# Will this change to a Trainium2 kernel pass its check?

The kernel runs 3 model parts in a row (falcon3, mt5d, qwen306) on the 8 cores of one Trainium2 chip. It is written with Tile and Bass and kept as a source tree under src/, which a build step joins into one file. The check builds it, runs it in the instruction-level simulator with the race detector on, and compares the outputs with a reference. The source before the change passes.

## The change

~~~diff
--- a/src/common/weave.py
+++ b/src/common/weave.py
@@ -4,7 +4,7 @@
 OPS = {"short": 0.22, "qwen306": 0.25, "qwen306b": 0.25, "whole": 0.45, "keys": 0.45, "reduce_a": 0.4, "reduce_b": 0.4}
 class Weaver:
     def __init__(self, env, order=None, known=None):
-        self.known, self.met = known or {}, {}
+        self.known, self.met, self.kept = known or {}, {}, set()
         self.env, self.now, self.step, self.events, self.banks = env, 0.0, 0, {}, {}
         self.replay, self.order, self.log, self.born = order, [], [], 0
         self.free = {"vector": 0.0, "scalar": 0.0}
@@ -12,6 +12,12 @@
         assert name not in self.events, name
         self.events[name] = None
         self._raised.append((name, delay))
+    def keep(self, bank):
+        self.kept.add(bank)
+        self.banks[bank] = float("inf")
+    def give(self, bank):
+        self.kept.discard(bank)
+        self.banks[bank] = self.now
     def spawn(self, generator):
         self._spawned.append(generator)
     def ready_at(self, task):
@@ -78,7 +84,7 @@
             task["steps"] += 1
             through = self.now + said[1] + self.delay(task)
             task["at"] = self.now if len(said) > 2 else through
-            if held is not None and held.startswith("bank:"):
+            if held is not None and held.startswith("bank:") and held not in self.kept:
                 self.banks[held] = through
         place = live.index(task)
         live[place:place] = [self.new(task["name"] + "+", generator) for generator in self._spawned]
--- a/src/mt5d/attention.py
+++ b/src/mt5d/attention.py
@@ -138,10 +138,15 @@
     take_queries(env, b, q)
     yield 0, 0.4
     yield "memory"
+    if b.split:
+        yield "bank:5"
+        env.weaver.keep("bank:5")
     parts = scores(env, b, sb["m_kc"], c.S, banks[:2])
     yield 1.0 + 0.2 * b.slots, 0.1
     stat, p = sb[f"m_stat_{s_}"], [sb[f"m_pc_{s_}{i}"] for i in range(b.slots)]
     yield from softmax(env, [(p[i][:], part, stat[:, 3 + i, :]) for i, part in enumerate(parts)], c.S)
+    if b.split:
+        env.weaver.give("bank:5")
     yield from mixed(env, b, 1, p, [sb["m_vc"][:, k, :] for k in range(c.SK)], banks)
     yield "loaded:m_wco1"
     yield from projected(env, b, 1, "m_wco", sb[f"m_x1_{s_}"], sb[f"m_x2_{s_}"][:], "mt5d_g_m", banks)
--- a/src/qwen306/cache.py
+++ b/src/qwen306/cache.py
@@ -21,9 +21,10 @@
     cos, sin = gains.of(env, "qwen306_cos"), gains.of(env, "qwen306_sin")
     nc.vector.tensor_scalar(sb["q_rot"][:], sb["q_rot"][:], sin, None, ALU.mult)
     nc.vector.scalar_tensor_tensor(sb["q_rope"][:], sb["ident32"][:], cos, sb["q_rot"][:], ALU.mult, ALU.add)
-def keys(env, bank):
+def keys(env, banks):
     nc, sb = env.nc, env.sb
     for b in range(c.B):
+        bank = banks[b % 2]
         yield f"loaded:q_kn{b // 4}"
         yield f"bank:{bank}"
         ps = env.ps.tile([128, c.ST, 128], BF16, bank, "kT")
@@ -36,6 +37,6 @@
         def empty():
             return copy(kT[:, b % 8, :], ps[:].rearrange("p s e -> p (s e)"))
         env.pipeline.run(engine, ps, [kn, sb["ident"]], [kT], fill, empty)
-        yield 4 * 0.07, 0.7
-    env.weaver.signal("keys")
+        yield 4 * 0.07, 0.7, "beside"
+    env.weaver.signal("keys", 0.7)
 
--- a/src/schedule.py
+++ b/src/schedule.py
@@ -33,7 +33,7 @@
     yield "sent:m0_s"
     yield "loaded:q_kn0"
     cache.rope_matrix(env)
-    yield from cache.keys(env, 2)
+    yield from cache.keys(env, (2, 5))
 def opens(env):
     yield "sent:m0_s"
     pairs = [("m0_w", "m_mixall0_w"), ("m1_s", "m_mixall1_s"), ("m1_w", "m_mixall1_w"), ("m2_s", "m_yall_s")]
@@ -76,10 +76,10 @@
         ("qwen306b", q_tasks.second_half(env, 6)),
         ("down_a1", ffn.down_part(env, a, 1, lambda env: env.weaver.signal("shares_a"))),
         ("down_b1", ffn.down_part(env, b, 1, lambda env: env.weaver.signal("shares_b"))),
+        ("keys", keys(env)),
         ("fold2", q_tasks.fold_gains(env, "sent:m0_w")),
         ("reduce_a", output.reduce(env, a)),
         ("memory", memory.task(env, 2, 5)),
-        ("keys", keys(env)),
         ("reduce_b", output.reduce(env, b)),
         ("store_a", output.store(env, a)),
         ("store_b", output.store(env, b)),
~~~

## Review

The diff adds keep and give to the Weaver in src/common/weave.py and lets the keys task alternate between banks 2 and 5. The Weaver, from the first hunk, is read up to line 80: how does a task acquire a bank, and what do the times in self.banks and the third element of a yield decide?

~~~text
$ cat -n src/common/weave.py | sed -n '1,80p'
1	from src.common.pe import warm
2	PATIENCE = 1.3
3	OP = 0.3
4	OPS = {"short": 0.22, "qwen306": 0.25, "qwen306b": 0.25, "whole": 0.45, "keys": 0.45, "reduce_a": 0.4, "reduce_b": 0.4}
5	class Weaver:
6	    def __init__(self, env, order=None, known=None):
7	        self.known, self.met = known or {}, {}
8	        self.env, self.now, self.step, self.events, self.banks = env, 0.0, 0, {}, {}
9	        self.replay, self.order, self.log, self.born = order, [], [], 0
10	        self.free = {"vector": 0.0, "scalar": 0.0}
11	    def signal(self, name, delay=0.0):
12	        assert name not in self.events, name
13	        self.events[name] = None
14	        self._raised.append((name, delay))
15	    def spawn(self, generator):
16	        self._spawned.append(generator)
17	    def ready_at(self, task):
18	        at, need = task["at"], task["need"]
19	        if need is not None and need.startswith("bank:"):
20	            at = max(at, self.banks.get(need, 0.0))
21	        elif need is not None:
22	            when = self.events.get(need)
23	            at = float("inf") if when is None else max(at, when)
24	        return at
25	    def may_run(self, task, soon):
26	        pe = self.known.get((task["name"], task["steps"]), task["pe"])
27	        return task["name"] in self.urgent or self.now + pe <= soon + PATIENCE
28	    def new(self, name, generator):
29	        self.born += 1
30	        return dict(id=self.born, name=name, gen=generator, at=self.now, need=None, pe=0.0, steps=0)
31	    def choose(self, live):
32	        while True:
33	            soon = min((self.ready_at(t) for t in live if t["name"] in self.urgent), default=float("inf"))
34	            ready = [t for t in live if self.ready_at(t) <= self.now and self.may_run(t, soon)]
35	            if ready:
36	                return ready[0]
37	            at = min(self.ready_at(t) for t in live if self.ready_at(t) > self.now)
38	            assert at < float("inf"), f"tasks wait for ever: {[(t['name'], t['need']) for t in live]}"
39	            if self.warm[0] <= self.now <= min(at - 0.5, self.warm[1]) and self.banks.get("bank:2", 0.0) <= self.now:
40	                return None
41	            self.now = at
42	    def delay(self, task):
43	        if task["pe"] > 3.0:
44	            return 0.0
45	        late, op = 0.0, OPS.get(task["name"], OP)
46	        for engine, count in self.env.counts(self.step).items():
47	            start = max(self.now, self.free[engine])
48	            self.free[engine] = start + count * op
49	            late = max(late, start - self.now)
50	        return late
51	    def run(self, tasks, urgent, warm_times):
52	        self.urgent, self.warm = urgent, warm_times
53	        live = [self.new(name, gen) for name, gen in tasks]
54	        while live:
55	            if self.replay:
56	                task = next((t for t in live if t["id"] == self.replay[len(self.order)]), None)
57	            else:
58	                task = self.choose(live)
59	            self.order.append(task and task["id"])
60	            if task is None:
61	                warm(self.env, 1, 2)
62	                self.now += 0.45
63	                continue
64	            self.advance(live, task)
65	    def advance(self, live, task):
66	        held, task["need"], self._raised, self._spawned = task["need"], None, [], []
67	        self.step += 1
68	        self.env.begin(self.step)
69	        begun = self.now
70	        said = next(task["gen"], None)
71	        done = said is None
72	        said = said or (0.0, 0.0)
73	        if isinstance(said, str):
74	            task["need"] = said
75	        else:
76	            self.now += said[0]
77	            self.met[task["name"], task["steps"]] = task["pe"] = said[0]
78	            task["steps"] += 1
79	            through = self.now + said[1] + self.delay(task)
80	            task["at"] = self.now if len(said) > 2 else through
~~~

The lines, together with the third hunk of the diff, showed that a task acquires a bank by yielding its name, that ready_at compares the time in self.banks, that a following numeric yield sets that time, and that a third element lets the task resume at self.now. The attention hunk keeps bank:5 around scores. Which banks do scores, softmax and mixed take there?

~~~text
$ cat -n src/mt5d/attention.py | sed -n '95,165p'
95	    yield cost(3 * n, b.w), 0
96	def projected(env, b, i, w, x, out, gain, banks):
97	    nc, sb, row = env.nc, env.sb, gains.of(env, gain)
98	    yield f"m{i}_{b.name}"
99	    if i == 0:
100	        for arrived in (("m_mostgot", "m_restgot", "m_mixall0_s"), ("m_mixall1_s", "m_mixall0_w"))[b.split]:
101	            env.stream.wait_for(arrived)
102	        env.stream.open(f"burst{int(b.split)}")
103	    mix = sb[f"m_mixall{i}_{b.name}"][:].rearrange("p (g h) (m t) -> p g m h t", h=2, m=2)
104	    halves = 2 if b.split else 1
105	    for j, (lo, hi) in enumerate(b.groups):
106	        y = env.ps.tile([128, hi - lo, b.n], F32, banks[j], "o")
107	        for d in range(lo, hi):
108	            cols = slice(d * 128, (d + 1) * 128)
109	            target = y[:, d - lo, :].rearrange("p (h t) -> p h t", h=halves)
110	            mm_group(nc, target, [(sb[f"{w}{m}"][:, g, cols], mix[:, g, m, 0:halves]) for m in range(2) for g in range(c.G)])
111	            yield cost(8, b.n), 0, "beside"
112	        nc.vector.tensor_tensor(out[:, lo:hi, :], y[:], x[:, lo:hi, :], ALU.add)
113	        squares(env, b, out[:, lo:hi, :], tiles=slice(lo, hi))
114	        gained = row[:, lo:hi].unsqueeze(2).to_broadcast([128, hi - lo, b.n])
115	        nc.vector.tensor_tensor(sb[f"m_h_{b.name}"][:, lo:hi, :], out[:, lo:hi, :], gained, ALU.mult)
116	    yield 0, 0.5 + 0.003 * b.n
117	def self_attention(env, b, banks):
118	    sb, s_ = env.sb, b.name
119	    yield "folded:m_wv"
120	    yield from project_self(env, b, banks)
121	    parts = scores(env, b, sb[f"m_k_{s_}"], b.n, banks[:2])
122	    yield cost(3, b.n), 0.1
123	    neg, stat, mask = (sb[f"{name}_{s_}"] for name in ("m_neg", "m_stat", "m_mask"))
124	    p = [sb[f"m_ps_{s_}{i}"] for i in range(b.slots)]
125	    window = env.ds((1 - env.half_dve) * b.w, b.n) if b.split else slice(0, b.n)
126	    work = [(p[i][:, 0 : b.n], part, stat[:, i, :], neg[:, i, :]) for i, part in enumerate(parts)]
127	    yield from masked_softmax(env, work, mask[:, window], b.n, sb[f"m_r_{s_}"][0 : b.width, :])
128	    yield from mixed(env, b, 0, p, [sb[f"m_v_{s_}"][:, i, :] for i in range(len(b.tiles))], banks)
129	    yield "loaded:m_wo1"
130	    yield from projected(env, b, 0, "m_wo", sb[b.x0], sb[f"m_x1_{s_}"][:], "mt5d_g_c", banks)
131	def cross_attention(env, b, banks):
132	    sb, s_ = env.sb, b.name
133	    yield "loaded:m_wcq"
134	    q, sums = with_sums(env, b, banks[2], b.w, "q")
135	    query_groups(env, b, "m_wcq", sb[f"m_h_{s_}"], q)
136	    inverse_rms(env, b, sums)
137	    yield cost(12, b.w) + cost(6, b.n), 0.7
138	    take_queries(env, b, q)
139	    yield 0, 0.4
140	    yield "memory"
141	    parts = scores(env, b, sb["m_kc"], c.S, banks[:2])
142	    yield 1.0 + 0.2 * b.slots, 0.1
143	    stat, p = sb[f"m_stat_{s_}"], [sb[f"m_pc_{s_}{i}"] for i in range(b.slots)]
144	    yield from softmax(env, [(p[i][:], part, stat[:, 3 + i, :]) for i, part in enumerate(parts)], c.S)
145	    yield from mixed(env, b, 1, p, [sb["m_vc"][:, k, :] for k in range(c.SK)], banks)
146	    yield "loaded:m_wco1"
147	    yield from projected(env, b, 1, "m_wco", sb[f"m_x1_{s_}"], sb[f"m_x2_{s_}"][:], "mt5d_g_m", banks)
~~~

The Weaver lines left open what scores does with its banks, and the attention hunk calls scores, softmax and mixed by name. The file is read from its head: in which PSUM banks does scores place its parts?

~~~text
$ cat -n src/mt5d/attention.py | sed -n '1,80p'
1	from concourse import mybir
2	from src.common import exchange, gains
3	from src.common.arena import BF16, F32
4	from src.common.norm import inverse
5	from src.common.pe import cool_cost as cost
6	from src.common.pe import mm_group, transpose
7	from src.common.softmax import masked_softmax, softmax
8	from src.mt5d import config as c
9	ALU = mybir.AluOpType
10	ACT = mybir.ActivationFunctionType
11	def squares(env, b, x, tiles=slice(None)):
12	    env.nc.scalar.activation(env.sb[f"m_sq_{b.name}"][:, tiles, :], x, ACT.Square)
13	def with_sums(env, b, bank, n, name):
14	    tile = env.ps.tile([128, 2 if b.sums else 3, n], F32, bank, name)
15	    sums = env.ps.tile([128, b.n], F32, b.sums, "norm")[:] if b.sums else tile[:, 2, :]
16	    return tile[:, 0:2, :], sums
17	def inverse_rms(env, b, sums):
18	    inverse(env, env.sb[f"m_r_{b.name}"][:], sums, env.sb[f"m_sq_{b.name}"], c.K, c.D)
19	def query_groups(env, b, w, x, out):
20	    own = env.ds(env.half_pe * b.w, b.w) if b.split else slice(0, b.n)
21	    for m, at in enumerate(c.TILES):
22	        mm_group(env.nc, out[:, m, :], [(env.sb[w][:, k, at : at + 128], x[:, k, own]) for k in range(c.K)])
23	def take_queries(env, b, ps):
24	    own = env.ds(env.half_dve * b.w, b.w) if b.split else slice(0, b.n)
25	    row = env.sb[f"m_r_{b.name}"][:, own].unsqueeze(1).to_broadcast([128, 2, b.w])
26	    env.nc.vector.scalar_tensor_tensor(env.sb[f"m_q_{b.name}"][:, :, 0 : b.w], ps, c.SCALE, row, ALU.mult, ALU.mult)
27	def project_self(env, b, banks):
28	    nc, sb = env.nc, env.sb
29	    x, r = sb[b.x0], sb[f"m_r_{b.name}"]
30	    q, sums = with_sums(env, b, banks[0], b.w, "q")
31	    query_groups(env, b, "m_wq", x, q)
32	    inverse_rms(env, b, sums)
33	    yield cost(12, b.w) + cost(6, b.n), 0, "beside"
34	    k = env.ps.tile([128, 2, b.n], F32, banks[1], "k")
35	    for m, at in enumerate(c.TILES):
36	        mm_group(nc, k[:, m, :], [(sb["m_wk"][:, j, at : at + 128], x[:, j, :]) for j in range(c.K)])
37	    yield cost(12, b.n), 0, "beside"
38	    take_queries(env, b, q)
39	    nc.vector.tensor_tensor(sb[f"m_k_{b.name}"][:], k[:], r[:].unsqueeze(1).to_broadcast([128, 2, b.n]), ALU.mult)
40	    pv = env.ps.tile([128, 2, c.HW], F32, banks[2], "v")
41	    for i, (t, n) in enumerate(b.tiles):
42	        mm_group(nc, pv[0:n, i, :], [(x[:, j, t : t + n], sb["m_wv"][:, j, :]) for j in range(c.K)])
43	        nc.scalar.copy(sb[f"m_v_{b.name}"][0:n, i, :], pv[0:n, i, :])
44	    yield cost(6 * len(b.tiles), c.HW), 0.4
45	def scores(env, b, keys, n, banks):
46	    views = {}
47	    if b.slots == 1:
48	        tile = env.ps.tile([128, n], F32, banks[0], "s")
49	        views[0], starts, of = tile, (0, 0, 0), (0, 0, 0)
50	    else:
51	        views[0] = env.ps.tile([b.w, n], F32, banks[0], "s")
52	        views[1] = env.ps.tile([b.w, 2 * n], F32, banks[1], "s")
53	        starts, of = (0, 0, n), (0, 1, 1)
54	    for h, (tile, at) in enumerate(c.HEADS):
55	        _, row, rows = b.rows[h]
56	        q, lo, hi = env.sb[f"m_q_{b.name}"][at : at + 64, tile, 0:rows], starts[h], starts[h] + n
57	        cuts = [lo] + [x for x in (512, 1024) if lo < x < hi] + [hi]
58	        for x, y in zip(cuts, cuts[1:]):
59	            out = views[of[h]][row : row + rows, x:y]
60	            env.nc.tensor.matmul(out, lhsT=q, rhs=keys[at : at + 64, tile, x - lo : y - lo], start=True, stop=True)
61	    return [views[of[s]][:, starts[s] : starts[s] + n] for s in range(b.slots)]
62	def mixed(env, b, i, p, v, banks):
63	    nc, sb = env.nc, env.sb
64	    n, pts = len(v), [sb[f"m_pt_{b.name}{slot}"] for slot in range(b.slots)]
65	    for slot in range(b.slots):
66	        pt = env.ps.tile([128, n, 128], BF16, banks[slot % 2], "pt")
67	        engine, copy = ((nc.vector, nc.vector.tensor_copy), (nc.scalar, nc.scalar.copy))[slot % 2]
68	        def fill():
69	            for k in range(n):
70	                last = transpose(env, pt[:, k, 0 : b.width], p[slot][:, k * 128 : (k + 1) * 128], rows=b.width)
71	            return last
72	        def empty():
73	            return copy(pts[slot][:, 0:n, :], pt[:, :, 0 : b.width])
74	        env.pipeline.run(engine, pt, [p[slot], sb["ident"]], [pts[slot]], fill, empty)
75	    yield b.slots * (0.05 + 0.06 * n), 0.3 + 0.07 * n
76	    mix = env.ps.tile([128, 3, 128], F32, banks[2], "mix")
77	    for h, (tile, _) in enumerate(c.HEADS):
78	        if b.slots == 1 and h == 1:
79	            continue
80	        slot, row, rows = b.rows[h]
~~~

The lines showed that with any number of slots but one scores puts a tile of n columns at banks[0] and one of 2*n columns at banks[1], cut at 512 and 1024, so several banks may be covered; b.split and the bank numbers were not shown. The last two hunks lie in src/schedule.py: which banks does each task there receive?

~~~text
$ cat -n src/schedule.py | sed -n '1,80p'
1	from src.common import consts, env as environment, exchange, gains
2	from src.falcon3 import config as f
3	from src.falcon3 import ffn, output
4	from src.falcon3 import plan as f_plan
5	from src.falcon3 import tasks as f_tasks
6	from src.mt5d import config as m
7	from src.mt5d import memory, prepare
8	from src.mt5d import plan as m_plan
9	from src.mt5d import tasks as m_tasks
10	from src.qwen306 import cache
11	from src.qwen306 import plan as q_plan
12	from src.qwen306 import tasks as q_tasks
13	URGENT = ("front", "project0", "hidden_a", "most", "rest", "short", "whole", "qwen306", "qwen306b")
14	DECLARED = ("f_mixall0", "f_mixall1", "f_xall0", "f_xall1")
15	def all_bufs():
16	    return consts.bufs() + gains.bufs() + f_plan.bufs() + m_plan.bufs() + q_plan.bufs()
17	def early(env):
18	    for b in m.BLOCKS.values():
19	        prepare.mask(env, b)
20	    cache.prepare(env)
21	def first_block(env):
22	    yield "hidden_a"
23	    parts = [((name, f"m_{name}all"), (f"got:{name}", f"m_{name}got")) for name, _ in m.PARTS]
24	    exchange.open(env, ("first", "m_firstall"), *parts[0], *parts[1], ("m0_s", "m_mixall0_s"))
25	    def send(env):
26	        m_tasks.send_first(env)
27	        m_tasks.send_part(env, 0)
28	    yield from ffn.down_part(env, f.BLOCKS[0], 0, send)
29	def second_block(env):
30	    yield from ffn.down_part(env, f.BLOCKS[1], 0, lambda env: m_tasks.send_part(env, 1))
31	    env.weaver.signal("sent:rest")
32	def keys(env):
33	    yield "sent:m0_s"
34	    yield "loaded:q_kn0"
35	    cache.rope_matrix(env)
36	    yield from cache.keys(env, 2)
37	def opens(env):
38	    yield "sent:m0_s"
39	    pairs = [("m0_w", "m_mixall0_w"), ("m1_s", "m_mixall1_s"), ("m1_w", "m_mixall1_w"), ("m2_s", "m_yall_s")]
40	    for b in f.BLOCKS:
41	        exchange.clear(env, f"f_y0all_{b.name}")
42	        pairs += [(f"y0s_{b.name}", f"f_yall_{b.name}"), (f"y0g_{b.name}", f"f_y0all_{b.name}")]
43	    exchange.open(env, *pairs)
44	    yield "sent:m1_s"
45	    exchange.open(env, ("q0", "q_recv0"), ("q1", "q_recv1"), ("m2_w", "m_yall_w"), ("m3_w", "m_y1all_w"))
46	def last_loads(env):
47	    for i, (event, arrived) in enumerate((("m2_s", "m_yall_s"), ("m1_w", "m_mixall1_w"))):
48	        yield event
49	        env.stream.wait_for(arrived)
50	        env.stream.open(f"burst{2 + i}")
51	def play(env):
52	    m_plan.window_loads(env)
53	    f_plan.loads(env)
54	    m_plan.loads(env)
55	    q_plan.loads(env)
56	    a, b = f.BLOCKS
57	    env.weaver.run([
58	        ("front", f_tasks.front(env, early)),
59	        ("opens", opens(env)),
60	        ("loads", last_loads(env)),
61	        ("spread", output.spread(env, (a, b), ("sent:m0_w", "sent:m1_s"))),
62	        ("fold", m_tasks.fold_gains(env, "sent:rest")),
63	        ("project0", f_tasks.project(env, 0)),
64	        ("hidden_a", ffn.hidden_part(env, a, 0)),
65	        ("project1", f_tasks.project(env, 1)),
66	        ("hidden_b", ffn.hidden_part(env, b, 0, grain=8)),
67	        ("hidden_a2", ffn.hidden_part(env, a, 1, grain=8)),
68	        ("hidden_b2", ffn.hidden_part(env, b, 1, grain=8)),
69	        ("down_a", first_block(env)),
70	        ("down_b", second_block(env)),
71	        ("most", m_tasks.add_part(env, 0, 5)),
72	        ("rest", m_tasks.add_part(env, 1, 5)),
73	        ("short", m_tasks.short(env, (6, 7, 6))),
74	        ("qwen306", q_tasks.chain(env, 6)),
75	        ("whole", m_tasks.block(env, m.BLOCKS["w"], (0, 3, 1))),
76	        ("qwen306b", q_tasks.second_half(env, 6)),
77	        ("down_a1", ffn.down_part(env, a, 1, lambda env: env.weaver.signal("shares_a"))),
78	        ("down_b1", ffn.down_part(env, b, 1, lambda env: env.weaver.signal("shares_b"))),
79	        ("fold2", q_tasks.fold_gains(env, "sent:m0_w")),
80	        ("reduce_a", output.reduce(env, a)),
~~~

The attention lines place tiles through env.ps.tile with a bank argument, and src/mt5d/attention.py imports its types from src/common/arena.py. How does that file turn a bank number into an address?

~~~text
$ cat -n src/common/arena.py | sed -n '1,80p'
1	from concourse import mybir
2	SBUF_BYTES = 207 * 1024
3	BANK = 2048
4	F32, BF16 = mybir.dt.float32, mybir.dt.bfloat16
5	WIDTH = {F32: 4, BF16: 2}
6	class Buf:
7	    def __init__(self, name, shape, dtype):
8	        self.name, self.shape, self.dtype = name, list(shape), dtype
9	        size = WIDTH[dtype]
10	        for n in shape[1:]:
11	            size *= n
12	        self.bytes = -(-size // 32) * 32
13	        self.offset = self.first = self.last = self.since = self.until = self.margin = None
14	def solve(bufs, slack=0.0):
15	    placed = []
16	    def apart(a, b):
17	        first, then = (a, b) if a.last < b.first else (b, a)
18	        margin = first.margin if first.margin > 5 else first.margin * slack
19	        return first.last < then.first and first.until + margin <= then.since
20	    for b in sorted(bufs, key=lambda b: (-b.bytes, b.first)):
21	        at = 0
22	        for o in sorted((o for o in placed if not apart(o, b)), key=lambda o: o.offset):
23	            if at + b.bytes <= o.offset:
24	                break
25	            at = max(at, o.offset + o.bytes)
26	        b.offset = at
27	        placed.append(b)
28	    return max(b.offset + b.bytes for b in placed)
29	def place(bufs, spans, clock, lent, loaded):
30	    used = [b for b in bufs if b.name in spans]
31	    for b in used:
32	        b.first, b.last = spans[b.name]
33	        b.since, b.until = clock[b.first], clock[b.last]
34	        b.margin = 12.0 if b.name in lent else 3.0
35	        if b.name in loaded:
36	            b.margin = 0.0
37	    for slack in (1.5, 1.0, 0.6, 0.3, 0.0):
38	        if solve(used, slack) <= SBUF_BYTES:
39	            return {b.name: b for b in used}
40	    raise AssertionError(f"SBUF plan needs {solve(used)} of {SBUF_BYTES} bytes")
41	class Arena:
42	    def __init__(self, pool, plan):
43	        self.pool, self.plan, self.tiles = pool, plan, {}
44	    def __getitem__(self, name):
45	        if name not in self.tiles:
46	            b = self.plan[name]
47	            self.tiles[name] = self.pool.tile(b.shape, b.dtype, name=name, offset=b.offset)
48	        return self.tiles[name]
49	class Banks:
50	    def __init__(self, pool):
51	        self.pool, self.count = pool, 0
52	    def tile(self, shape, dtype, bank, name="ps"):
53	        self.count += 1
54	        return self.pool.tile(list(shape), dtype, name=f"{name}_{self.count}", offset=bank * BANK)
~~~

The attention lines use b.split, b.slots, b.w and b.sums without their values, and the diff uses bank:5 as a literal. A grep over the whole of src asks: which tasks yield a bank name, who reads or writes the banks table, and where is slots set?

~~~text
$ grep -rnE 'bank:|\.banks|split=|split:|slots|^S\b|^S,|S, |ST =|SK\b.*=|sums=|Weaver\(' src
src/qwen306/config.py:1:B, D, HEAD, FFN, PAST = 16, 1024, 128, 3072, 512
src/qwen306/config.py:6:ST = PAST // 128
src/qwen306/cache.py:28:        yield f"bank:{bank}"
src/common/weave.py:8:        self.env, self.now, self.step, self.events, self.banks = env, 0.0, 0, {}, {}
src/common/weave.py:19:        if need is not None and need.startswith("bank:"):
src/common/weave.py:20:            at = max(at, self.banks.get(need, 0.0))
src/common/weave.py:39:            if self.warm[0] <= self.now <= min(at - 0.5, self.warm[1]) and self.banks.get("bank:2", 0.0) <= self.now:
src/common/weave.py:81:            if held is not None and held.startswith("bank:"):
src/common/weave.py:82:                self.banks[held] = through
src/common/env.py:3:from src.common.exchange import GROUPS, Exchanges
src/common/env.py:11:        self.weaver = Weaver(self, order, known)
src/common/env.py:48:        with tc.collective(replica_groups=GROUPS, shared_outs=free, sems=sems) as cc:
src/mt5d/config.py:9:SK = S // 128
src/mt5d/config.py:14:        self.slots = 1 + rows[-1][0]
src/mt5d/config.py:15:        self.width = 128 if self.slots == 1 else w
src/mt5d/plan.py:34:            Buf(f"m_neg_{s}", [rows, b.slots, n], F32),
src/mt5d/plan.py:46:        for i in range(b.slots):
src/mt5d/memory.py:10:        yield f"bank:{bank}"
src/mt5d/memory.py:23:            yield f"bank:{bank}"
src/mt5d/memory.py:32:        yield f"bank:{bank}"
src/mt5d/attention.py:47:    if b.slots == 1:
src/mt5d/attention.py:61:    return [views[of[s]][:, starts[s] : starts[s] + n] for s in range(b.slots)]
src/mt5d/attention.py:64:    n, pts = len(v), [sb[f"m_pt_{b.name}{slot}"] for slot in range(b.slots)]
src/mt5d/attention.py:65:    for slot in range(b.slots):
src/mt5d/attention.py:75:    yield b.slots * (0.05 + 0.06 * n), 0.3 + 0.07 * n
src/mt5d/attention.py:78:        if b.slots == 1 and h == 1:
src/mt5d/attention.py:81:        cols = slice(0, 128) if b.slots == 1 and h == 0 else slice(row, row + rows)
src/mt5d/attention.py:87:    if b.slots == 1:
src/mt5d/attention.py:124:    p = [sb[f"m_ps_{s_}{i}"] for i in range(b.slots)]
src/mt5d/attention.py:141:    parts = scores(env, b, sb["m_kc"], c.S, banks[:2])
src/mt5d/attention.py:142:    yield 1.0 + 0.2 * b.slots, 0.1
src/mt5d/attention.py:143:    stat, p = sb[f"m_stat_{s_}"], [sb[f"m_pc_{s_}{i}"] for i in range(b.slots)]
src/mt5d/ffn.py:35:        if b.split:
src/mt5d/ffn.py:42:    if b.split:
src/mt5d/prepare.py:16:    for i in range(b.slots):
src/falcon3/config.py:12:        self.name, self.half, self.banks, self.t0, self.n = name, half, banks, half * H, H
src/falcon3/output.py:18:        yield "bank:2"
src/falcon3/ffn.py:16:    yield "bank:2"
src/falcon3/ffn.py:26:    ps = env.ps.tile([128, 4, b.n], F32, b.banks[i % 2], "gu")
src/falcon3/ffn.py:82:        yield from down(env, b, 8 * part + 4 * i, 4, b.banks[i])
~~~

The lines showed whole on banks (0, 3, 1), memory on 2 and 5, most and rest on 5, and Banks.tile placing by bank*2048 with no check of its own. Open hazard: a tile of keys in bank 5 meeting scores, memory, most, rest or a falcon3 tile. Where is each tile placed, over which banks, in the whole source?

~~~text
$ grep -rnE 'ps\.tile\(|BLOCKS = |BLOCKS\b.*Block\(|Block\(|^D, |^K, |S = |self\.split|, S\b.*=|pipeline|\.rows, self|urgent' src
src/qwen306/config.py:8:COLS = PAST + B
src/qwen306/attention.py:16:    ps = env.ps.tile([128, 512], F32, bank, "qkv")
src/qwen306/attention.py:27:    sums = env.ps.tile([128, 48], F32, bank + 1, "sums")
src/qwen306/attention.py:34:    turned = env.ps.tile([128, 48], F32, bank, "turned")
src/qwen306/attention.py:46:    s = env.ps.tile([128, 1024], F32, bank, "s")
src/qwen306/attention.py:60:    pt = env.ps.tile([128, 5, 128], BF16, bank, "pt")
src/qwen306/attention.py:68:    mix = env.ps.tile([128, 4, 16, 2], F32, bank + 1, "mix")
src/qwen306/cache.py:29:        ps = env.ps.tile([128, c.ST, 128], BF16, bank, "kT")
src/qwen306/cache.py:38:        env.pipeline.run(engine, ps, [kn, sb["ident"]], [kT], fill, empty)
src/qwen306/blocks.py:15:    y = env.ps.tile([128, c.K, c.B], F32, bank, "y")
src/qwen306/blocks.py:34:    gu = env.ps.tile([128, 7, c.B], F32, bank, "gu")
src/qwen306/blocks.py:47:    y = env.ps.tile([128, c.K, c.B], F32, bank, "y")
src/qwen306/blocks.py:61:        rows = env.ps.tile([c.B, 4, 128], BF16, bank + 1 - i, "out")
src/common/arena.py:2:SBUF_BYTES = 207 * 1024
src/common/gains.py:3:ROWS = (
src/common/gains.py:21:    ps = env.ps.tile([128, TOTAL], BF16, bank, "gains")
src/common/stream.py:33:        tiles = [self.env.sb[name] for name in sent] + self.env.pipeline.latest()
src/common/weave.py:4:OPS = {"short": 0.22, "qwen306": 0.25, "qwen306b": 0.25, "whole": 0.45, "keys": 0.45, "reduce_a": 0.4, "reduce_b": 0.4}
src/common/weave.py:27:        return task["name"] in self.urgent or self.now + pe <= soon + PATIENCE
src/common/weave.py:33:            soon = min((self.ready_at(t) for t in live if t["name"] in self.urgent), default=float("inf"))
src/common/weave.py:51:    def run(self, tasks, urgent, warm_times):
src/common/weave.py:52:        self.urgent, self.warm = urgent, warm_times
src/common/consts.py:4:EPS = 1.0e-6
src/common/env.py:4:from src.common.pipeline import Pipeline
src/common/env.py:13:        self.pipeline = Pipeline(self)
src/common/exchange.py:4:GROUPS = [list(range(8))]
src/common/exchange.py:5:ARMS = 128
src/common/exchange.py:62:    ps = env.ps.tile([rows, cols], F32, bank, name)
src/common/pe.py:14:    ps = env.ps.tile([128, 512], F32, bank, "warm")
src/common/shards.py:2:PAIRS = ("core_a", "core_b")
src/common/pipeline.py:1:PAIRS = 4
src/mt5d/config.py:1:D, HEAD, FFN, S = 768, 64, 2048, 640
src/mt5d/config.py:5:TILES = (0, 64)
src/mt5d/config.py:6:HEADS = ((0, 0), (0, 64), (1, 64))
src/mt5d/config.py:12:        self.name, self.n, self.w, self.rows, self.x0 = name, n, w, rows, x0
src/mt5d/config.py:13:        self.split = w < n
src/mt5d/config.py:19:        self.sums = 4 if self.split else None
src/mt5d/config.py:20:        self.groups = ((0, 2), (2, 4), (4, 6)) if self.split else ((0, 6),)
src/mt5d/config.py:21:PARTS = (("most", 128), ("rest", 64))
src/mt5d/config.py:22:BLOCKS = {
(78 lines in all)
~~~

The schedule lines showed that tasks wait on signals, and the changed keys task now signals keys with a delay of 0.7 and yields beside. The arena lines did not show what orders overlapping tiles. A grep for signals asks: who waits for keys, memory and the other events that bound the time of bank 5?

~~~text
$ grep -rnE 'signal\(|yield "|yield f"' src
src/schedule.py:22:    yield "hidden_a"
src/schedule.py:31:    env.weaver.signal("sent:rest")
src/schedule.py:33:    yield "sent:m0_s"
src/schedule.py:34:    yield "loaded:q_kn0"
src/schedule.py:38:    yield "sent:m0_s"
src/schedule.py:44:    yield "sent:m1_s"
src/schedule.py:77:        ("down_a1", ffn.down_part(env, a, 1, lambda env: env.weaver.signal("shares_a"))),
src/schedule.py:78:        ("down_b1", ffn.down_part(env, b, 1, lambda env: env.weaver.signal("shares_b"))),
src/qwen306/attention.py:15:    yield "folded:q_wv"
src/qwen306/attention.py:59:    yield "loaded:q_v3"
src/qwen306/cache.py:27:        yield f"loaded:q_kn{b // 4}"
src/qwen306/cache.py:28:        yield f"bank:{bank}"
src/qwen306/cache.py:40:    env.weaver.signal("keys")
src/qwen306/blocks.py:14:    yield "loaded:q_wo"
src/qwen306/blocks.py:20:    env.weaver.signal("q0", 4.0)
src/qwen306/blocks.py:24:    yield "q0"
src/qwen306/blocks.py:33:    yield "loaded:q_wu1"
src/qwen306/blocks.py:46:    yield "loaded:q_wd1"
src/qwen306/blocks.py:53:    env.weaver.signal("q1", 6.0)
src/qwen306/blocks.py:57:    yield "q1"
src/qwen306/tasks.py:11:        yield f"loaded:{w}"
src/qwen306/tasks.py:14:        env.weaver.signal(f"folded:{w}")
src/qwen306/tasks.py:24:    yield "m2_s"
src/qwen306/tasks.py:28:    yield "keys"
src/common/weave.py:11:    def signal(self, name, delay=0.0):
src/mt5d/memory.py:6:    yield "attended"
src/mt5d/memory.py:8:        yield f"loaded:m_mem{s // 3}"
src/mt5d/memory.py:10:        yield f"bank:{bank}"
src/mt5d/memory.py:19:    yield "loaded:m_wck"
src/mt5d/memory.py:23:            yield f"bank:{bank}"
src/mt5d/memory.py:29:    yield "loaded:m_wcv"
src/mt5d/memory.py:32:        yield f"bank:{bank}"
src/mt5d/memory.py:38:    env.weaver.signal("memory", 0.5)
src/mt5d/attention.py:93:    env.weaver.signal(f"m{i}_{b.name}", 5.0 if b.split else 4.0)
src/mt5d/attention.py:94:    env.weaver.signal(f"sent:m{i}_{b.name}")
src/mt5d/attention.py:98:    yield f"m{i}_{b.name}"
src/mt5d/attention.py:119:    yield "folded:m_wv"
src/mt5d/attention.py:129:    yield "loaded:m_wo1"
src/mt5d/attention.py:133:    yield "loaded:m_wcq"
src/mt5d/attention.py:140:    yield "memory"
(79 lines in all)
~~~

The greps showed S = 640, so the second scores tile of whole covers 2*640*4 = 5120 bytes from bank 3, into bank 5, and keys is awaited at src/qwen306/tasks.py:28; the listing was cut at 40 lines. In src/common/pipeline.py, which keys calls: how are fill, empty and reuse of a bank ordered?

~~~text
$ cat -n src/common/pipeline.py | sed -n '1,75p'
1	PAIRS = 4
2	class Pipeline:
3	    def __init__(self, env):
4	        self.env, self.count = env, 0
5	        self.last = {}
6	        self.ring = [[env.tc.alloc_semaphore(f"pipe{i}_{end}") for end in ("full", "empty")] for i in range(PAIRS)]
7	    def run(self, engine, psum, reads, writes, fill, empty):
8	        full, done = self.ring[self.count % PAIRS]
9	        self.last[self.count % PAIRS] = [reads[0], *writes]
10	        self.count += 1
11	        with self.env.tc.tile_critical(done={(full, 1): list(reads), (done, 1): [psum, *writes]}):
12	            fill().then_inc(full, 1)
13	            engine.wait_ge(full, 1)
14	            empty().then_inc(done, 1)
15	    def latest(self):
16	        return [tile for tiles in self.last.values() for tile in tiles]
~~~

The pair of greps left open whether keys drops its bank before its next tile, and the diff changes the loop of cache.keys. Which engine empties each tile of keys, and what does the loop write?

~~~text
$ cat -n src/qwen306/cache.py | sed -n '1,42p'
1	from concourse import mybir
2	from src.common import consts, gains
3	from src.common.arena import BF16
4	from src.common.pe import transpose
5	from src.qwen306 import config as c
6	ALU = mybir.AluOpType
7	def prepare(env):
8	    nc, sb = env.nc, env.sb
9	    rot = sb["q_rot"][:]
10	    consts.diagonal(nc, rot, 128, -1.0, ahead=-64)
11	    nc.gpsimd.affine_select(out=rot, in_=rot, pattern=[[-1, 128]], compare_op=ALU.not_equal, fill=1.0, base=64, channel_multiplier=1)
12	    nc.gpsimd.memset(sb["q_maskT"][:], 0.0)
13	    nc.gpsimd.affine_select(
14	        out=sb["q_maskT"][:], in_=sb["q_maskT"][:], pattern=[[-4, 4], [-1, 16], [0, 2]],
15	        compare_op=ALU.is_equal, fill=consts.OFF, base=0, channel_multiplier=1,
16	    )
17	    nc.gpsimd.memset(sb["q_qb"][:], 0.0)
18	    nc.gpsimd.memset(sb["q_qf"][:], 0.0)
19	def rope_matrix(env):
20	    nc, sb = env.nc, env.sb
21	    cos, sin = gains.of(env, "qwen306_cos"), gains.of(env, "qwen306_sin")
22	    nc.vector.tensor_scalar(sb["q_rot"][:], sb["q_rot"][:], sin, None, ALU.mult)
23	    nc.vector.scalar_tensor_tensor(sb["q_rope"][:], sb["ident32"][:], cos, sb["q_rot"][:], ALU.mult, ALU.add)
24	def keys(env, bank):
25	    nc, sb = env.nc, env.sb
26	    for b in range(c.B):
27	        yield f"loaded:q_kn{b // 4}"
28	        yield f"bank:{bank}"
29	        ps = env.ps.tile([128, c.ST, 128], BF16, bank, "kT")
30	        kn, kT = sb[f"q_kn{b // 4}"], sb[f"q_kT{b // 8}"]
31	        engine, copy = ((nc.vector, nc.vector.tensor_copy), (nc.scalar, nc.scalar.copy))[b % 2]
32	        def fill():
33	            for s in range(c.ST):
34	                last = transpose(env, ps[:, s, :], kn[:, b % 4, s, :])
35	            return last
36	        def empty():
37	            return copy(kT[:, b % 8, :], ps[:].rearrange("p s e -> p (s e)"))
38	        env.pipeline.run(engine, ps, [kn, sb["ident"]], [kT], fill, empty)
39	        yield 4 * 0.07, 0.7
40	    env.weaver.signal("keys")
~~~

The earlier listing of PSUM tiles stopped at 40 lines before the falcon3 and remaining mt5d files. The open hazard of bank 5 needs them: which tiles does src/falcon3 place, with which bank numbers?

~~~text
$ grep -rnE 'ps\.tile\(|Block\(|"[abws]":|banks = |bank, |, bank\)|, banks\)|banks\[|dict\(' src/falcon3
src/falcon3/config.py:11:    def __init__(self, name, half, banks):
src/falcon3/config.py:13:BLOCKS = (Block("a", 0, (3, 4)), Block("b", 1, (0, 1)))
src/falcon3/output.py:19:        ps = env.ps.tile([b.n, 128], F32, 2, "y0")
src/falcon3/attention.py:8:    s = env.ps.tile([128, keys], F32, 4 + h, "s")
src/falcon3/attention.py:14:    pt = env.ps.tile([128, h + 1, 128], BF16, 6, "pt")
src/falcon3/attention.py:20:    mix = env.ps.tile([128, 2, 128], F32, 7, "mix")
src/falcon3/ffn.py:17:    ps = env.ps.tile([128, c.H], F32, 2, "r")
src/falcon3/ffn.py:26:    ps = env.ps.tile([128, 4, b.n], F32, b.banks[i % 2], "gu")
src/falcon3/ffn.py:41:def down(env, b, lo, n, bank):
src/falcon3/ffn.py:45:    ps = env.ps.tile([128, n, b.n], F32, bank, "down")
src/falcon3/ffn.py:82:        yield from down(env, b, 8 * part + 4 * i, 4, b.banks[i])
src/falcon3/qkv.py:7:    lo, hi = (env.ps.tile([128, 2, c.T], F32, b, "qk") for b in range(2))
src/falcon3/qkv.py:8:    return lo, hi, [env.ps.tile([128, c.T], F32, 2 + h, "v") for h in range(2)]
src/falcon3/prep.py:20:    cs = env.ps.tile([128, 2, c.T], BF16, 4, "cs")
src/falcon3/prep.py:27:    rb = env.ps.tile([128, c.T], F32, 5, "rb")
src/falcon3/prep.py:36:    ps = env.ps.tile([128, 4, 2, 2, 64], BF16, 6 + g % 2, "xt")
src/falcon3/prep.py:51:    ps = env.ps.tile([128, 2, c.T], BF16, 6, "xown")
src/falcon3/oproj.py:10:    y = [env.ps.tile([128, c.H + m], F32, 2 * m + h, "o") for m in range(2)]
~~~

The grep answered for falcon3: its Blocks use banks 3, 4 and 0, 1. Pipeline.run showed that fill and empty of keys are issued in one step, with psum and writes released on a ring of PAIRS = 4 semaphore pairs. Still open: do most, rest and memory hold a bank 5 tile over a yield, so that keys could take it?

~~~text
$ grep -rnE '[( ,{]bank[,)}]|add_part|[( ]ps[],)[]|yield [0-9c]|exchange\.[a-z]+\(' src/mt5d
src/mt5d/memory.py:4:def task(env, bank, second):
src/mt5d/memory.py:9:        bank, second = second, bank
src/mt5d/memory.py:10:        yield f"bank:{bank}"
src/mt5d/memory.py:11:        ps = env.ps.tile([128, c.K, 128], BF16, bank, "memT")
src/mt5d/memory.py:15:                last = transpose(env, ps[:, k, :], mem[:, s % 3, k * 128 : (k + 1) * 128])
src/mt5d/memory.py:17:        out(env, s % 2, ps, [mem, sb["ident"]], memT, memT[:, :, s * 128 : (s + 1) * 128], ps[:], fill)
src/mt5d/memory.py:18:        yield 6 * 0.06, 0.9, "beside"
src/mt5d/memory.py:22:            bank, second = second, bank
src/mt5d/memory.py:23:            yield f"bank:{bank}"
src/mt5d/memory.py:24:            ps = env.ps.tile([128, 320], F32, bank, "kc")
src/mt5d/memory.py:27:            out(env, m, ps, [w, memT], kc, kc[:, m, lo:hi], ps[:], lambda: mm_group(env.nc, ps[:], pairs))
src/mt5d/memory.py:28:            yield cost(6, 320), 0.7, "beside"
src/mt5d/memory.py:31:        bank, second = second, bank
src/mt5d/memory.py:32:        yield f"bank:{bank}"
src/mt5d/memory.py:33:        ps = env.ps.tile([128, c.HW], F32, bank, "vc")
src/mt5d/memory.py:36:        out(env, 1 - s % 2, ps, [w, memT], vc, vc[:, s, :], ps[:], lambda: mm_group(env.nc, ps[:], pairs))
src/mt5d/memory.py:37:        yield cost(6, c.HW), 0.5, "beside"
src/mt5d/memory.py:39:def out(env, which, ps, reads, target, to, source, fill):
src/mt5d/memory.py:42:    env.pipeline.run(engine, ps, reads, [target], fill, lambda: copy(to, source))
src/mt5d/attention.py:13:def with_sums(env, b, bank, n, name):
src/mt5d/attention.py:14:    tile = env.ps.tile([128, 2 if b.sums else 3, n], F32, bank, name)
src/mt5d/attention.py:23:def take_queries(env, b, ps):
src/mt5d/attention.py:26:    env.nc.vector.scalar_tensor_tensor(env.sb[f"m_q_{b.name}"][:, :, 0 : b.w], ps, c.SCALE, row, ALU.mult, ALU.mult)
src/mt5d/attention.py:33:    yield cost(12, b.w) + cost(6, b.n), 0, "beside"
src/mt5d/attention.py:37:    yield cost(12, b.n), 0, "beside"
src/mt5d/attention.py:44:    yield cost(6 * len(b.tiles), c.HW), 0.4
src/mt5d/attention.py:92:    exchange.gather(env, f"m{i}_{b.name}", out[:].rearrange("p m t -> p (m t)"))
src/mt5d/attention.py:95:    yield cost(3 * n, b.w), 0
src/mt5d/attention.py:111:            yield cost(8, b.n), 0, "beside"
src/mt5d/attention.py:116:    yield 0, 0.5 + 0.003 * b.n
src/mt5d/attention.py:122:    yield cost(3, b.n), 0.1
src/mt5d/attention.py:137:    yield cost(12, b.w) + cost(6, b.n), 0.7
src/mt5d/attention.py:139:    yield 0, 0.4
src/mt5d/attention.py:142:    yield 1.0 + 0.2 * b.slots, 0.1
src/mt5d/ffn.py:24:    yield cost(30, b.n), 0.1
src/mt5d/ffn.py:38:                nc.vector.scalar_tensor_tensor(out[:, d], x2, 0.125, ps, ALU.mult, ALU.add)
src/mt5d/ffn.py:43:        exchange.spread(env, f"m2_{s}", sb[f"m_y_{s}"][:].rearrange("p r f -> p (r f)"))
src/mt5d/ffn.py:45:        exchange.gather(env, f"m2_{s}", sb[f"m_y_{s}"][:].rearrange("p r k -> p (r k)"))
src/mt5d/ffn.py:47:    yield cost(2 * c.K, b.n), 0, "beside"
src/mt5d/ffn.py:53:    yield cost(8, c.K * b.part), 0.4
(52 lines in all)
~~~

The last result answered for memory: each tile goes to out and Pipeline.run before the yield at lines 18, 28 and 37. It did not show add_part, so most and rest stay open, as do the Tile rules for the semaphore ring and mt5d/ffn tiles. Does the check pass with the kept bank 5?

## Verdict

1. Change: keys alternates banks 2 and 5, moves ahead of memory and resumes with beside; whole keeps bank:5 from scores to the end of softmax.
2. Heaviest risk: whole has banks (0, 3, 1) (schedule.py:75) and S = 640. Its second scores tile covers 2*640*4 = 5120 bytes from 3*2048 = 6144 to 11264; bank 5 starts at 5*2048 = 10240. A kT tile placed in bank 5 between scores and the end of softmax would share bytes with those scores.
3. Before, keys used bank 2 and whole waited for memory, the bank 5 user it could meet. Now keep sets infinity, ready_at blocks keys, and the guarded numeric yield leaves it so. give follows softmax in issue order; mixed takes p, not parts. This closes the hazard.
4. No cycle is visible: whole holds bank 5 without awaiting keys in the lines read, and give restores a finite time.
5. Keys against memory: cache.py:29-39 and memory.py:10-37 issue fill and empty before yielding, so neither leaves a tile half used. This is closed.
6. Ring of four pairs: memory already alternates banks and engines through Pipeline.run. Tile's ordering of reuse was not read; open, likely safe.
7. Open: add_part on bank 5 and the mt5d/ffn tiles; likely away from keys in time or issued whole. SBUF replanning by place and load order under the new task order are also open. Passing weighs most.

Forecast: passes.

## The check

~~~text
tile_stack_falcon3_mt5d_qwen306.py: 38 modules, 1869 lines
Relative error of output 0 in the simulator: 4.513e-03
Relative error of output 1 in the simulator: 7.266e-03
Relative error of output 2 in the simulator: 7.130e-03
1 passed
~~~

## What the pass rests on

The check passed, with relative errors of at most 7.266e-03. The safety likely rests on keep("bank:5") in src/mt5d/attention.py. Whether its removal opens a window depends on softmax, which src/mt5d/attention.py imports from src/common/softmax.py: between which yields does softmax read the scores?

~~~text
$ grep -rnE . src/common/softmax.py
1:from concourse import mybir
2:ALU = mybir.AluOpType
3:ACT = mybir.ActivationFunctionType
4:AX = mybir.AxisListType
5:BIG = 3.0e38
6:def softmax(env, parts, n):
7:    for _, scores, stats in parts:
8:        env.nc.vector.tensor_reduce(stats[:, 0:1], scores, AX.X, ALU.max, negate=True)
9:    yield 0, 0.2 + n / 900
10:    yield from _finish(env, [(probs, scores, stats) for probs, scores, stats in parts], 1.0, n)
11:def masked_softmax(env, parts, mask, n, row=None):
12:    for _, scores, stats, negated in parts:
13:        env.nc.vector.tensor_tensor_reduce(negated, scores, mask, -1.0, BIG, ALU.add, ALU.min, stats[:, 0:1])
14:    yield 0, 0.3 + n / 900
15:    yield from _finish(env, [(probs, negated, stats) for probs, _, stats, negated in parts], -1.0, n, row)
16:def _finish(env, parts, sign, n, row=None):
17:    nc = env.nc
18:    for probs, scores, stats in parts:
19:        nc.scalar.activation(probs, scores, ACT.Exp, bias=stats[:, 0:1], scale=sign, accum_out=stats[:, 1:2])
20:    yield 0, 0.3 + n / 1200
21:    for probs, _, stats in parts:
22:        nc.vector.reciprocal(stats[:, 2:3], stats[:, 1:2])
23:        if row is None:
24:            nc.vector.tensor_scalar(probs, probs, stats[:, 2:3], None, ALU.mult)
25:        else:
26:            nc.vector.scalar_tensor_tensor(probs, probs, stats[:, 2:3], row, ALU.mult, ALU.mult)
27:    yield 0, 0.3 + n / 1500
~~~

The lines showed two reads of the scores, tensor_reduce at line 8 and Exp at line 19, with a yield of 0.2 + n/900 between, so another task can run there. When a tile takes an offset where an older tile is still to be read, what does the pool do: wait, refuse or end the older one?

~~~text
$ grep -rnE 'tile slot|overlap|already released|was released|auto.?release|release.*(older|previous|offset)|offset=.*(overlap|release)' lib/concourse
(library or docs, not printed)
~~~

The lib lines did not show what the pool does with a tile whose bytes a newer tile takes; they pointed to lib/concourse/tile_rust.pyi, among others, without deciding it. The docs on Tile may say it: does a tile placed at a fixed offset wait for the older one, or end it?

~~~text
$ grep -rnE 'offset=|fixed offset|release' docs
(library or docs, not printed)
~~~

The grep pointed to docs/trainium-docs/programming-models/02-tile.md lines 48 to 65: overlapping tiles may be placed by hand, a first write waits for earlier tiles, and lines 246 and 281 speak of the release. What does that page say of an older tile that is used again after a newer one was written?

~~~text
$ cat -n docs/trainium-docs/programming-models/02-tile.md | sed -n '46,66p'
(library or docs, not printed)
~~~

The page showed at its line 48, for tiles placed with offset=, that the first write to a tile is held back until tiles written before on those bytes have been used for the last time, and at line 62 that a single instruction reading one tile and writing another on shared bytes ends the compile in a deadlock. So the first write of a kT tile in bank 5 would wait for the scores. Is a keys tile due between tensor_reduce and Exp once keep is gone?

keep("bank:5") stops keys from placing a kT tile in bank 5 between scores and the last read of the scores, Exp in src/common/softmax.py:19. Without it, the numeric yield after scores frees bank 5 early. An odd b of keys then likely transposes into bank 5 and empties it with nc.scalar.copy ahead of Exp on the scalar engine. The transposes wait for the last use of the scores, which is Exp, and Exp likely stands behind that copy: a cycle of waits, which Tile's scheduler likely refuses at the build.

~~~diff
--- a/src/mt5d/attention.py
+++ b/src/mt5d/attention.py
@@ -140,7 +140,6 @@
     yield "memory"
     if b.split:
         yield "bank:5"
-        env.weaver.keep("bank:5")
     parts = scores(env, b, sb["m_kc"], c.S, banks[:2])
     yield 1.0 + 0.2 * b.slots, 0.1
     stat, p = sb[f"m_stat_{s_}"], [sb[f"m_pc_{s_}{i}"] for i in range(b.slots)]
~~~

Likely a deadlock at the build: Tile's scheduler should report a kT tile waiting for a slot while Exp of whole waits behind the copy. If keys has no tile due in that window, the check passes.

~~~text
tile_stack_falcon3_mt5d_qwen306.py: 38 modules, 1868 lines
E   concourse.bass_interp.DeadlockException: Deadlock detected!
E   Tile kT_111_2854 (needed by I-4545, InstRemoteWaitInc from src/common/pipeline.py:11) is waiting for a slot of tag 'offset=10240 bytes=2048 bufs=1 align_bytes=32' of pool 'banks' (bufs=1); live tiles on the bytes of that tag's free slots: s_109_2830.
E   If tiles on the same bytes must be live at the same time, give one of them other bytes, for example with offset= or a larger ring window.
Core 0 deadlocked waiting for tile slot kT_111_2854 (space=PSUM, bytes=262144, tag=Some("offset=10240 bytes=2048 bufs=1 align_bytes=32_banks_100")) in I-4545
(cores stuck: [0]; every core's waits and its program are in check.log)
1 failed
~~~

## Why

In src/mt5d/attention.py the second cross-attention scores tile of whole covers 5120 bytes from bank 3 and reaches into bank 5, which starts at 10240. keep("bank:5") holds that bank's time at infinity until give, after softmax, so the Weaver issues no kT tile there in between. With only the keep line removed, the build deadlocked: kT_111_2854 waited for a slot at offset 10240 while s_109_2830, which fits that scores tile, was live. The printed message does not show the whole cycle; that Exp stood behind the scalar copy of keys remains likely. To carry away: in these runs a kT tile issued in bank 5 while those scores were live deadlocked the build, whereas keys on bank 2 alone, or kept out of bank 5 from those scores until softmax ended, passed.

Read before the verdict: src/common/weave.py:1-80, src/mt5d/attention.py:95-165, src/mt5d/attention.py:1-80, src/schedule.py:1-80, src/common/arena.py:1-80, src/common/pipeline.py:1-75, src/qwen306/cache.py:1-42.
